# Will this change to a Trainium2 kernel pass its check?

The kernel runs 3 model parts in a row (w2v, aftf, olmo1) on the 8 cores of one Trainium2 chip. It is written with Tile and Bass and kept as a source tree under src/, which a build step joins into one file. The check builds it, runs it in the instruction-level simulator with the race detector on, and compares the outputs with a reference. The source before the change passes.

## The change

~~~diff
--- a/src/aftf/groups.py
+++ b/src/aftf/groups.py
@@ -1,7 +1,7 @@
 from types import SimpleNamespace
 from src.aftf.config import BA, BM, BUP, EPS, GA, GM, MINE
 ENTER = SimpleNamespace(T=MINE, at=0, z="zg2", h="x1_s", vec="vec2", gain=GA, bias=BA, banks=(4, 5))
-PROJECT = SimpleNamespace(T=MINE, mix="mix2_d", w=("wo2a", "wo2b"), bias_row=None, halves=(0, 2), xb="xC", x="xC", z="zg2", scratch="stg2", row=1, eps=EPS, after="bd2")
+PROJECT = SimpleNamespace(T=MINE, mix="mix2_d", w=("wo2a", "wo2b"), bias_row=None, sums=(0, 1), turned=(2, 3), turn="turnC", xb="xC", x="xC", z="zg2", scratch="stg2", row=1, eps=EPS, after="bd2")
 def stripe(h):
     return SimpleNamespace(
         T=32, at=32 * h, z="zg2", h=f"h2_s{h}", vec="vec2", gain=GM, bias=BM, banks=((4, 5), (0, 2))[h], hd=f"h2_d{h}", wup="wup2", hid=f"hid2_{h}", bup=BUP,
--- a/src/aftf/plan.py
+++ b/src/aftf/plan.py
@@ -20,6 +20,7 @@
     "rden": (114 * KB, (128, 512), F32, 10, 10),
     "mix2_s": (119 * KB, (128, 8, 64), BF16, 10, 12),
     "mix2_d": (120 * KB, (128, 8, 64), BF16, 10, 12),
+    "turnC": (115 * KB, (128, 2, 256), BF16, 12, 12),
     "xC": (110 * KB, (64, 1024), F32, 8, 15),
     "zg2": (205 * KB, (64, 1024), BF16, 8, 15),
     **{f"h2_s{h}": (124 * KB + 512 + 512 * h, (128, 8, 32), BF16, 12, 14) for h in range(2)},
--- a/src/common/project.py
+++ b/src/common/project.py
@@ -1,31 +1,37 @@
 from src.common import norms
 from src.common.section import section
 from src.common.types import ACTF, ALU
-def matmuls(K, p, loads=()):
-    nc, a, T = K.nc, K.A, p.T
-    mix, ws = a[p.mix], [a[n] for n in p.w]
+def run(K, p, loads=()):
+    nc, a, T, ident = K.nc, K.A, p.T, K.A["ident"]
+    mix, ws, turn, x, xb, sc = a[p.mix], [a[n] for n in p.w], a[p.turn], a[p.x], a[p.xb], a[p.scratch][0 : p.T, p.row, :]
     with section(K, "project_" + p.x) as s:
-        for half, bank in enumerate(p.halves):
-            ps, cols = a.bank(bank)[0:T, :], slice(512 * half, 512 * half + 512)
-            if p.bias_row:
-                nc.tensor.matmul(ps, lhsT=a["ones"][0:1, 0:T], rhs=a[p.bias_row][0:1, cols], start=True, stop=False)
-                s.last(s.pe, a["ones"], a[p.bias_row])
-            for r in range(8):
-                mm = nc.tensor.matmul(ps, lhsT=mix[:, r, :], rhs=ws[r * len(ws) // 8][:, r % (8 // len(ws)), cols], start=r == 0 and not p.bias_row, stop=r == 7)
-                if half == r == 0:
-                    K.stream.put(K, s, loads, s.pe.tick(mm))
-            s.free(s.pe.tick(mm), a.pair[bank // 2])
-        s.last(s.pe, mix, *ws)
-def statistics(K, p):
-    nc, a, T = K.nc, K.A, p.T
-    x, xb, sc = a[p.x], a[p.xb], a[p.scratch][0:T, p.row, :]
-    with section(K, "stats_" + p.x) as s:
-        for half, bank in enumerate(p.halves):
-            ps, cols = a.bank(bank), slice(512 * half, 512 * half + 512)
-            s.dve.wait(s.dve.tick(nc.vector.tensor_tensor(out=x[:, cols], in0=xb[:, cols], in1=ps[0:T, :], op=ALU.add)))
-            s.last(s.dve, a.pair[bank // 2])
+        copied = []
+        for half, (clock, copy) in enumerate(((s.dve, nc.vector.tensor_copy), (s.act, nc.scalar.copy))):
+            ps = a.bank(p.sums[half])[:, 0 : 4 * T]
+            for j in range(4):
+                out, cols = ps[:, T * j : T * j + T], slice(512 * half + 128 * j, 512 * half + 128 * j + 128)
+                if p.bias_row:
+                    nc.tensor.matmul(out, lhsT=a[p.bias_row][0:1, cols], rhs=a["ones"][0:1, 0:T], start=True, stop=False)
+                    s.last(s.pe, a["ones"], a[p.bias_row])
+                for r in range(8):
+                    w = ws[r * len(ws) // 8][:, r % (8 // len(ws)), cols]
+                    mm = nc.tensor.matmul(out, lhsT=w, rhs=mix[:, r, :], start=r == 0 and not p.bias_row, stop=r == 7)
+                    if half == j == r == 0:
+                        K.stream.put(K, s, loads, s.pe.tick(mm))
+            clock.wait(s.pe.tick(mm))
+            copied.append(clock.tick(copy(turn[:, half, :], ps)))
+            s.last(clock, turn, a.pair[p.sums[half] // 2])
+        for half in range(2):
+            ps, cols = a.half(p.turned[half])[0:T, 0:512], slice(512 * half, 512 * half + 512)
+            s.pe.wait(copied[half])
+            for j in range(4):
+                mm = nc.tensor.transpose(ps[:, 128 * j : 128 * j + 128], turn[:, half, T * j : T * j + T], ident[:, :])
+            s.dve.wait(s.pe.tick(mm))
+            s.dve.wait(s.dve.tick(nc.vector.tensor_tensor(out=x[:, cols], in0=xb[:, cols], in1=ps, op=ALU.add)))
+            s.last(s.dve, a.pair[p.turned[half] // 2])
             ready = s.dve.tick(nc.vector.bn_stats(out=sc[:, 2 + 6 * half : 8 + 6 * half], in_=x[:, cols]))
         norms.rstd(s, nc, sc, p.eps, a["power"][0:T, 0:1], norms.mean_var(s, nc, sc, ready))
+        s.last(s.pe, mix, turn, ident, *ws)
         s.last(s.dve, x, xb)
         s.last(s.pool, a["power"], a[p.scratch])
 def norm(K, p):
--- a/src/schedule.py
+++ b/src/schedule.py
@@ -39,8 +39,7 @@
         attend.steps(K, both, 12, rest, head=lambda s: w2v_enter.tiles(K, s))
         scatter(K, "mixA_d", "mixA_s")
         attend.steps(K, both, 3, rest, kept=attend.FLIPS, loads={0: olmo1_load.gate_up(K, "up_l0", "up_h0", "up_l1")})
-        project.matmuls(K, A)
-        project.statistics(K, A)
+        project.run(K, A)
         aftf_load.columns(K)
         project.norm(K, A)
         project.columns(K, A)
@@ -65,9 +64,8 @@
         project.columns(K, aftf_groups.ENTER)
         x1 = gather(K, "x1_d", "x1_s", later=True)
         enter.residual(K, a["yA"])
-        project.matmuls(K, B)
+        project.run(K, B)
         near.weigh(K)
-        project.statistics(K, B)
         near.flip(K)
         project.norm(K, B)
         project.columns(K, B)
@@ -79,8 +77,7 @@
         olmo1_fold.run(K, "gate", 0)
         tables.load(K, ACTF.Gelu_apprx_tanh)
         mlp.run(K, B, (0, 1), loads=aftf_load.late(K, 1))
-        project.matmuls(K, P, aftf_load.up(K) + aftf_load.down(K))
-        project.statistics(K, P)
+        project.run(K, P, aftf_load.up(K) + aftf_load.down(K))
         project.norm(K, P)
         mlp.run(K, B, (2,))
         for p in (C, D):
--- a/src/w2v/groups.py
+++ b/src/w2v/groups.py
@@ -4,7 +4,7 @@
 def names(g, banks):
     n = g.name
     return SimpleNamespace(
-        T=g.mine, mix=f"mix{n}_d", w=("wo1",), bias_row="bo1", halves=((0, 2), (6, 7))["AB".index(n)], xb=f"x{n}b", x="x" + n, z="zg", h=f"h{n}_s", scratch="stg1", row="AB".index(n), vec="vec1", gain=GM, bias=BM, eps=EPS,
+        T=g.mine, mix=f"mix{n}_d", w=("wo1",), bias_row="bo1", sums=((0, 1), (6, 7))["AB".index(n)], turned=((2, 3), (0, 1))["AB".index(n)], turn="turn" + n, xb=f"x{n}b", x="x" + n, z="zg", h=f"h{n}_s", scratch="stg1", row="AB".index(n), vec="vec1", gain=GM, bias=BM, eps=EPS,
         after="bd1", banks=banks, hd=f"h{n}_d", wup="wup1", hid="hid" + n, bup=BUP, wdn="wdn1", ps=f"p{n}_s", pd=f"p{n}_d", y="y" + n, at=0,
     )
 GROUP = {"A": names(A, (5, 7)), "B": names(B, (4, 5))}
--- a/src/w2v/plan.py
+++ b/src/w2v/plan.py
@@ -44,6 +44,8 @@
     **{f"pB_d{h}": (143 * KB + 6144 * h, (128, 8, 384), BF16, 11, 13) for h in range(2)},
     "yA": (193 * KB, (64, 1024), BF16, 8, 10),
     "yB": (195 * KB, (96, 1024), BF16, 13, 14),
+    "turnA": (112 * KB, (128, 2, 256), BF16, 4, 7),
+    "turnB": (119 * KB, (128, 2, 384), BF16, 8, 9),
     "rows0": (22 * KB, (1, 2304), BF16, 0, 0),
     "rows1": (27 * KB, (1, 2688), BF16, 0, 1),
     "vec0": (198 * KB + 576, (128, 18), F32, 0, 2),
~~~

## Review

The change swaps the operands of the projection matmuls, copies the sums into new tiles turnA, turnB and turnC, and transposes them back. The new tiles are placed by address in plan files. This read of src/w2v/plan.py asks which tiles share the bytes from 112 KB and 119 KB with turnA and turnB, and over which steps they live.

~~~text
$ cat -n src/w2v/plan.py | sed -n '1,80p'
1	from src.common.types import BF16, F32
2	KB = 1024
3	PLAN = {
4	    **{f"xt{t}": ((46 + 2 * t) * KB, (128, 1024), BF16, 0, 0) for t in range(5)},
5	    "xe1": (56 * KB, (80, 1024), BF16, 0, 0),
6	    "sq": (147 * KB + 512, (128, 4, 1024), BF16, 0, 0),
7	    "h0_s": (58 * KB, (128, 8, 80), BF16, 0, 1),
8	    "h0_0": (0, (128, 8, 640), BF16, 0, 2),
9	    "h0_1": (10 * KB, (128, 8, 640), BF16, 0, 2),
10	    "wq1": (121 * KB, (128, 8, 128), BF16, 0, 2),
11	    "wk1": (123 * KB, (128, 8, 128), BF16, 0, 2),
12	    "wv1": (125 * KB, (128, 8, 128), BF16, 0, 2),
13	    "vT": (190 * KB, (128, 640), BF16, 1, 2),
14	    "qA": (135 * KB, (128, 512), BF16, 0, 6),
15	    "qB": (136 * KB, (128, 768), BF16, 0, 6),
16	    "kT0": (137 * KB + 512, (128, 1280), BF16, 0, 6),
17	    "kT1": (156 * KB + 256, (128, 1280), BF16, 0, 7),
18	    "v": (140 * KB, (128, 10, 128), BF16, 0, 6),
19	    "p0": (142 * KB + 512, (128, 640), BF16, 2, 6),
20	    "p1": (142 * KB + 1792, (128, 640), BF16, 2, 6),
21	    "p2": (142 * KB + 3072, (128, 640), BF16, 2, 6),
22	    "p3": (142 * KB + 4352, (128, 640), BF16, 2, 6),
23	    **{f"pT{i}": ((181 * KB, 147 * KB + 512)[i // 2] + 4480 * (i % 2), (128, 5, 448), BF16, 2, 6) for i in range(4)},
24	    "wo1": (70 * KB, (128, 8, 1024), BF16, 0, 7),
25	    "wup1": (86 * KB, (128, 8, 512), BF16, 0, 9),
26	    "wdn1": (94 * KB, (128, 4, 1024), BF16, 0, 11),
27	    "xA": (102 * KB, (64, 1024), F32, 0, 8),
28	    "xB": (106 * KB, (96, 1024), F32, 0, 13),
29	    "xAb": (110 * KB, (64, 1024), BF16, 0, 5),
30	    "xBb": (195 * KB, (96, 1024), BF16, 0, 9),
31	    "mixA_s": (114 * KB, (128, 8, 64), BF16, 2, 4),
32	    "mixA_d": (115 * KB, (128, 8, 64), BF16, 0, 4),
33	    "mixB_s": (116 * KB, (128, 8, 96), BF16, 3, 7),
34	    "mixB_d": (117 * KB + 512, (128, 8, 96), BF16, 0, 7),
35	    "hA_s": (121 * KB, (128, 8, 64), BF16, 4, 6),
36	    "hB_s": (122 * KB, (128, 8, 96), BF16, 7, 9),
37	    "hA_d": (127 * KB, (128, 8, 512), BF16, 0, 6),
38	    "hB_d": (143 * KB, (128, 8, 768), BF16, 7, 9),
39	    "hidA": (159 * KB, (128, 4, 512), BF16, 6, 6),
40	    "hidB": (159 * KB, (128, 4, 768), BF16, 9, 11),
41	    **{f"pA_s{h}": (165 * KB + 4096 * h, (128, 8, 256), BF16, 6, 7) for h in range(2)},
42	    **{f"pA_d{h}": (173 * KB + 4096 * h, (128, 8, 256), BF16, 0, 8) for h in range(2)},
43	    **{f"pB_s{h}": (181 * KB + 6144 * h, (128, 8, 384), BF16, 12, 13) for h in range(2)},
44	    **{f"pB_d{h}": (143 * KB + 6144 * h, (128, 8, 384), BF16, 11, 13) for h in range(2)},
45	    "yA": (193 * KB, (64, 1024), BF16, 8, 10),
46	    "yB": (195 * KB, (96, 1024), BF16, 13, 14),
47	    "rows0": (22 * KB, (1, 2304), BF16, 0, 0),
48	    "rows1": (27 * KB, (1, 2688), BF16, 0, 1),
49	    "vec0": (198 * KB + 576, (128, 18), F32, 0, 2),
50	    "vec1": (197 * KB, (128, 40), F32, 0, 13),
51	    "bo1": (66 * KB, (1, 1024), BF16, 0, 7),
52	    "bd1": (68 * KB, (96, 1024), BF16, 0, 13),
53	    "st1": (62 * KB + 512, (128, 6, 16), F32, 0, 1),
54	    "stg1": (197 * KB + 768, (128, 2, 16), F32, 4, 13),
55	    "att1": (63 * KB, (128, 22, 4), F32, 2, 6),
56	    "zg": (64 * KB, (96, 1024), BF16, 4, 7),
57	}
~~~

The third new tile, turnC, is placed at 115 KB with steps 12 to 12. This read of src/aftf/plan.py asks which tiles lie on those bytes and what their last two fields are.

~~~text
$ cat -n src/aftf/plan.py | sed -n '1,70p'
1	from src.common.types import BF16, F32
2	KB = 1024
3	PLAN = {
4	    "pos": (42 * KB, (128, 4, 512), BF16, 2, 9),
5	    "nearT": (156 * KB + 256, (128, 1280), BF16, 8, 10),
6	    "wq2": (22 * KB, (128, 8, 128), BF16, 6, 10),
7	    "wk2": (24 * KB, (128, 8, 128), BF16, 6, 10),
8	    "wv2": (20 * KB, (128, 8, 128), BF16, 6, 10),
9	    "wup2": (26 * KB, (128, 8, 512), BF16, 12, 14),
10	    "wdn2": (34 * KB, (128, 4, 1024), BF16, 12, 14),
11	    "wo2a": (165 * KB, (128, 4, 1024), BF16, 8, 12),
12	    "wo2b": (173 * KB, (128, 4, 1024), BF16, 9, 12),
13	    "x1_s": (123 * KB + 512, (128, 8, 64), BF16, 8, 10),
14	    "x1_d": (135 * KB, (128, 8, 512), BF16, 7, 10),
15	    "heT": (62 * KB, (128, 512), BF16, 10, 10),
16	    "hvT": (63 * KB, (128, 512), BF16, 10, 10),
17	    "sig": (64 * KB, (128, 512), BF16, 10, 10),
18	    "heN": (65 * KB, (128, 4, 128), BF16, 10, 10),
19	    "hvN": (66 * KB, (128, 4, 128), BF16, 10, 10),
20	    "rden": (114 * KB, (128, 512), F32, 10, 10),
21	    "mix2_s": (119 * KB, (128, 8, 64), BF16, 10, 12),
22	    "mix2_d": (120 * KB, (128, 8, 64), BF16, 10, 12),
23	    "xC": (110 * KB, (64, 1024), F32, 8, 15),
24	    "zg2": (205 * KB, (64, 1024), BF16, 8, 15),
25	    **{f"h2_s{h}": (124 * KB + 512 + 512 * h, (128, 8, 32), BF16, 12, 14) for h in range(2)},
26	    **{f"h2_d{h}": ((127 + 4 * h) * KB, (128, 8, 256), BF16, 10, 14) for h in range(2)},
27	    **{f"hid2_{h}": ((155 + 2 * h) * KB, (128, 4, 256), BF16, 14, 14) for h in range(2)},
28	    **{f"p2_{h}_s{j}": ((165 + 8 * h + 2 * j) * KB, (128, 8, 128), BF16, 14, 15) for h in range(2) for j in range(2)},
29	    **{f"p2_{h}_d{j}": ((169 + 8 * h + 2 * j) * KB, (128, 8, 128), BF16, 13, 15) for h in range(2) for j in range(2)},
30	    "y2": (42 * KB, (64, 1024), BF16, 15, 17),
31	    "bo2": (199 * KB, (64, 1024), BF16, 2, 8),
32	    "bd2": (201 * KB, (64, 1024), BF16, 2, 15),
33	    "vec2": (197 * KB + 160, (128, 40), F32, 0, 15),
34	    "rows20": (159 * KB, (1, 2432), BF16, 0, 5),
35	    "rows21": (165 * KB, (1, 2560), BF16, 0, 5),
36	    "stg2": (197 * KB + 512, (128, 3, 16), F32, 4, 15),
37	    "negmax": (198 * KB + 512, (128, 8), F32, 0, 10),
38	    "bkrow": (198 * KB + 128, (1, 128), BF16, 0, 10),
39	}
~~~

turnB at 119 KB covers 1536 bytes, so it reaches into mix2_d at 120 KB. The order of calls in src/schedule.py decides what precedes each projection on each engine. This read asks which calls stand between the old matmuls and statistics.

~~~text
$ cat -n src/schedule.py | sed -n '1,80p'
1	from src.aftf import enter, mix, near
2	from src.aftf import groups as aftf_groups
3	from src.aftf import load as aftf_load
4	from src.aftf import plan as aftf_plan
5	from src.common import arena, consts, exchange, finish, mlp, project, stores, tables, warm
6	from src.common.context import Kernel
7	from src.common.types import ACTF
8	from src.olmo1 import down, gateup
9	from src.olmo1 import enter as olmo1_enter
10	from src.olmo1 import fold as olmo1_fold
11	from src.olmo1 import load as olmo1_load
12	from src.olmo1 import plan as olmo1_plan
13	from src.w2v import attend, load, qkv
14	from src.w2v import enter as w2v_enter
15	from src.w2v import config as w2v
16	from src.w2v import plan as w2v_plan
17	from src.w2v.groups import GROUP
18	PLAN = {**consts.PLAN, **w2v_plan.PLAN, **aftf_plan.PLAN, **olmo1_plan.PLAN}
19	def run(tc, ins, outs):
20	    nc = tc.nc
21	    with nc.sbuf_tensor("arena", [128, arena.SIZE // 4], arena.F32) as slab:
22	        K = Kernel(tc, ins, outs, arena.Arena(nc, slab, PLAN))
23	        with tc.manual_schedule():
24	            stages(K)
25	def stages(K):
26	    a, load_ = K.A, K.stream.issue
27	    A, B, (C, D), P = GROUP["A"], GROUP["B"], aftf_groups.STRIPES, aftf_groups.PROJECT
28	    load_(K, "first", load.first(K))
29	    load.entered(K)
30	    consts.make(K)
31	    qkv.zeros(K)
32	    load_(K, "late_rows", load.late_rows(K) + aftf_load.rows(K))
33	    K.read_rank()
34	    with exchange.round_of(K, 5, "h0_1", "mixA_d", "hA_d", "pA_d0", "pA_d1"):
35	        w2v_enter.rows_first(K)
36	        gather(K, "h0_1", "h0_s")
37	        both = attend.Attend(K, (w2v.A, w2v.B))
38	        rest = qkv.Rest(K, load.project(K) + load.kept(K) + load.up(K) + load.down(K) + load.after(K) + aftf_load.positions(K) + aftf_load.after(K) + olmo1_load.vectors(K))
39	        attend.steps(K, both, 12, rest, head=lambda s: w2v_enter.tiles(K, s))
40	        scatter(K, "mixA_d", "mixA_s")
41	        attend.steps(K, both, 3, rest, kept=attend.FLIPS, loads={0: olmo1_load.gate_up(K, "up_l0", "up_h0", "up_l1")})
42	        project.matmuls(K, A)
43	        project.statistics(K, A)
44	        aftf_load.columns(K)
45	        project.norm(K, A)
46	        project.columns(K, A)
47	        gather(K, "hA_d", "hA_s")
48	        attend.steps(K, both, 5, rest)
49	        tables.load(K, ACTF.Gelu_apprx_tanh)
50	        olmo1_load.cast(K)
51	        mlp.run(K, A, range(4), range(4), dve=False, loads=olmo1_load.gate_up(K, "up_h1") + aftf_load.early(K) + olmo1_load.gate_up(K, "gate_l0"))
52	        olmo1_fold.run(K, "up", 0)
53	        olmo1_fold.run(K, "up", 1)
54	        scatter(K, "pA_d0", "pA_s0")
55	        project.bias(K, A)
56	        mlp.run(K, A, downs=range(4, 8), dve=False)
57	        pA = scatter(K, "pA_d1", "pA_s1", later=True)
58	        attend.steps(K, both, 6, rest, loads={4: aftf_load.late(K, 0)})
59	        pA()
60	    with exchange.round_of(K, 6, "mixB_d", "x1_d", "hB_d", "mix2_d", "h2_d0", "h2_d1"):
61	        scatter(K, "mixB_d", "mixB_s")
62	        finish.run(K, A, ("stg2", 0))
63	        warm.run(K, 9)
64	        enter.run(K, a["yA"])
65	        project.columns(K, aftf_groups.ENTER)
66	        x1 = gather(K, "x1_d", "x1_s", later=True)
67	        enter.residual(K, a["yA"])
68	        project.matmuls(K, B)
69	        near.weigh(K)
70	        project.statistics(K, B)
71	        near.flip(K)
72	        project.norm(K, B)
73	        project.columns(K, B)
74	        x1()
75	        gather(K, "hB_d", "hB_s")
76	        project.bias(K, B)
77	        mix.run(K, olmo1_load.gate_up(K, "gate_h0"))
78	        scatter(K, "mix2_d", "mix2_s")
79	        olmo1_fold.run(K, "gate", 0)
80	        tables.load(K, ACTF.Gelu_apprx_tanh)
~~~

src/schedule.py imports arena from src/common and builds it with the joined plan. This read asks how the arena shares bytes between tiles, and what it does with the last two fields of a plan entry.

~~~text
$ cat -n src/common/arena.py | sed -n '1,60p'
1	from src.common.types import BF16, F32
2	SIZE = 207 * 1024
3	PAIRS = 4
4	ROOT = {"y0_root": [1280, 1024], "y1_root0": [256, 1024], "y1_root1": [256, 1024], "y2_root": [256, 2048]}
5	def width(shape, dtype):
6	    n = 4 if dtype == F32 else 2
7	    for d in shape[1:]:
8	        n *= d
9	    return n
10	def check(plan):
11	    rows = [(o, o + width(s, t), a, b, n) for n, (o, s, t, a, b) in plan.items()]
12	    for i, (lo, hi, a, b, n) in enumerate(rows):
13	        assert hi <= SIZE and lo % 32 == 0, f"{n} ends at {hi}"
14	        for lo2, hi2, a2, b2, n2 in rows[:i]:
15	            assert hi <= lo2 or hi2 <= lo or b < a2 or b2 < a, f"{n} and {n2} share bytes in stages {max(a, a2)}..{min(b, b2)}"
16	class Arena:
17	    def __init__(self, nc, slab, plan):
18	        check(plan)
19	        base = nc.lookup_mloc(slab).addr
20	        self.t = {n: nc.alloc_sbuf_tensor_at(n, list(s), t, offset=base + o) for n, (o, s, t, _, _) in plan.items()}
21	        for name, shape in ROOT.items():
22	            self.t[name] = nc.dram_tensor(name, shape, BF16)
23	        self.pair = [nc.alloc_psum_tensor(f"pair{i}", [128, 2, 512], F32) for i in range(PAIRS)]
24	    def __getitem__(self, name):
25	        return self.t[name]
26	    def bank(self, i):
27	        return self.pair[i // 2][:, i % 2, :]
28	    def half(self, i):
29	        return self.pair[i // 2][:, i % 2, :].bitcast(BF16)
~~~

The rounds in src/schedule.py name mixB_d, x1_d, hB_d and mix2_d together at line 60. This read asks when a peer may write into a destination tile after a round is opened.

~~~text
$ cat -n src/common/exchange.py | sed -n '1,80p'
1	from contextlib import contextmanager
2	from concourse import mybir
3	from concourse.replica_groups import get_cc_xor_peer_info
4	from src.common.section import whole
5	from src.common.types import CORES, GROUPS
6	@contextmanager
7	def round_of(K, transfers, *filled):
8	    outs = [whole(K.A[n]) for n in filled]
9	    with K.tc.collective(replica_groups=GROUPS, shared_outs=outs, sems=transfers) as cc:
10	        K.round = (cc, iter(cc.sems))
11	        yield
12	        assert next(K.round[1], None) is None, "the round has transfers left"
13	def send(K, dst, src, later, **how):
14	    cc, sems = K.round
15	    arrived = next(sems)
16	    with K.nc.named_scope("send_" + src.tensor.name):
17	        inc = cc.remote_dma_broadcast_einops(dst, src, remote_sem=arrived, **how)
18	        if later:
19	            return lambda: cc.wait_inc(arrived, inc, acquire=[dst], block_collective=True)
20	        cc.wait_inc(arrived, inc, acquire=[dst])
21	def gather(K, dst, src, later=False):
22	    flat = src if len(src.shape) == 2 else src.rearrange("p k t -> p (k t)")
23	    return send(K, dst, flat, later, repeat="R p c -> S p R c")
24	def scatter(K, dst, src, later=False):
25	    return send(K, dst, src, later, rearrange="R p S c -> S p R c")
26	def to_root(K, dst, parts, queue):
27	    cc, sems = K.round
28	    arrived = next(sems)
29	    for place, src in parts(0):
30	        queue.dma_start(out=place, in_=src)
31	    for arm in K.tc.SwitchCoreId([mybir.EngineType.Pool], n=128):
32	        rank = arm.logical % CORES
33	        if rank:
34	            peer = get_cc_xor_peer_info(arm.logical, rank)
35	            for place, src in parts(rank):
36	                cc.remote_dma(place, src, remote_sem=arrived, pid=peer.peer_pid, routing_id=peer.peer_routing_id, dma_engine_mask=peer.peer_dma_mask)
37	        else:
38	            masks = [get_cc_xor_peer_info(arm.logical + r, r).peer_dma_mask for r in range(1, CORES)]
39	            cc.wait_entry_barrier(synchronizes=[whole(dst)])
40	            cc.wait_inc(arrived, len(parts(0)) * sum(m.bit_count() for m in masks), acquire=[whole(dst)])
~~~

Both the old and the new projection use section, s.last and the clocks. This read of src/common/section.py asks what these record and which waits a later section gets from them.

~~~text
$ cat -n src/common/section.py | sed -n '1,80p'
1	from contextlib import contextmanager
2	ENGINES = ("tensor", "scalar", "vector", "gpsimd")
3	def whole(t):
4	    return t[tuple(slice(None) for _ in t.shape)]
5	class Clock:
6	    def __init__(self, section, engine, sem):
7	        self.section, self.engine, self.sem, self.n, self.seen = section, engine, sem, 0, {}
8	    def tick(self, step):
9	        step.then_inc(self.sem, 1)
10	        self.n += 1
11	        return self, self.n
12	    def wait(self, *marks):
13	        for clock, n in marks:
14	            if clock.section is self.section and self.seen.get(clock, 0) < n:
15	                self.seen[clock] = n
16	                self.engine.wait_ge(clock.sem, n)
17	class Section:
18	    def __init__(self, nc, sems, done):
19	        self.done, self.at_end, self.loads = done, {}, {}
20	        self.sp = Clock(self, nc.sync, None)
21	        self.clocks = [Clock(self, getattr(nc, e), sem) for e, sem in zip(ENGINES, sems)]
22	        self.pe, self.act, self.dve, self.pool = self.clocks
23	    def free(self, mark, *tensors):
24	        self.done.setdefault((mark[0].sem, mark[1]), []).extend(map(whole, tensors))
25	    def last(self, clock, *tensors):
26	        for t in tensors:
27	            self.at_end[clock, t.name] = t
28	    def close(self):
29	        for (clock, _), t in self.at_end.items():
30	            self.free((clock, clock.n), t)
31	        for c in self.clocks:
32	            if c.n:
33	                self.done.setdefault((c.sem, c.n), [])
34	@contextmanager
35	def section(K, name):
36	    done = {}
37	    with K.nc.named_scope(name), K.tc.tile_critical(name=name, done=done):
38	        s = Section(K.nc, K.sems, done)
39	        yield s
40	        s.close()
~~~

The plan check at src/common/arena.py line 15 accepts shared bytes where the stage ranges are disjoint, and turnB ends in stage 9 while mix2_d starts in stage 10. mix2_d is a shared output of the round of line 60. This search asks where the library defines shared_outs, wait_inc and the entry barrier.

~~~text
$ grep -rnE 'shared_outs|def wait_inc|entry_barrier|block_collective' lib/concourse
(library or docs, not printed)
~~~

The search in lib/concourse/tile.py showed wait_inc at line 727. This read asks whether a wait that is not blocking executes anything on Pool.

~~~text
$ cat -n lib/concourse/tile.py | sed -n '727,806p'
(library or docs, not printed)
~~~

By the docstring of wait_inc, a wait on one of the block's own semaphores (not a kept one) without block_collective executes nothing itself. The wait for hB_d at line 75 of src/schedule.py is of this kind, so its marker likely does not hold the later mix2_s send. This search asks which tiles the mixing step reads and writes and which engines do it.

~~~text
$ grep -rnE . src/aftf/mix.py
1:from src.aftf.config import BQ, BV
2:from src.aftf.near import columns
3:from src.common.section import section
4:from src.common.types import ACTF, ALU, AX
5:def project(K, s, bank, w, bias_row=None):
6:    nc, a = K.nc, K.A
7:    x = a["x1_d"][:, :, :].rearrange("p r (k h i) -> p k h r i", k=8, h=2)
8:    ps = a.bank(bank)
9:    if bias_row is not None:
10:        nc.tensor.matmul(ps, lhsT=bias_row, rhs=a["ones"][:, :], start=True, stop=False)
11:    for k in range(8):
12:        step = nc.tensor.matmul(ps, lhsT=a[w][:, k, :], rhs=x[:, k], start=k == 0 and bias_row is None, stop=k == 7)
13:    return ps, s.pe.tick(step)
14:def flip(K, s, ps, src, dst, ready, clock, copy):
15:    nc = K.nc
16:    s.pe.wait(ready)
17:    for r in range(4):
18:        step = nc.tensor.transpose(ps[:, 128 * r : 128 * r + 128], src[:, 128 * r : 128 * r + 128], K.A["ident"][:, :])
19:    clock.wait(s.pe.tick(step))
20:    return clock.tick(copy(dst[:, :, :], ps.rearrange("p (r f) -> p r f", r=4)))
21:def weigh(K, s, bank, src, ready):
22:    nc = K.nc
23:    s.pe.wait(ready)
24:    for r in range(4):
25:        out, near = K.A.bank(bank)[:, 128 * r : 512], K.A["nearT"][:, columns(r)]
26:        step = nc.tensor.matmul(out, lhsT=src[:, r, :], rhs=near, start=r == 0, stop=r == 3, skip_group_check=True)
27:    return s.pe.tick(step)
28:def run(K, loads=()):
29:    nc, a = K.nc, K.A
30:    vec, m = a["vec2"], a["negmax"]
31:    heT, hvT, sig, heN, hvN, rden = (a[n] for n in ("heT", "hvT", "sig", "heN", "hvN", "rden"))
32:    with section(K, "mix") as s:
33:        k, full = project(K, s, 0, "wk2", a["bkrow"][:, :])
34:        s.dve.wait(full)
35:        top = s.dve.tick(nc.vector.tensor_reduce(out=m[:, 4:5], in_=k, axis=AX.X, op=ALU.max, negate=True))
36:        s.act.wait(top)
37:        heavy = s.act.tick(nc.scalar.activation(out=heT[:, :], in_=k, func=ACTF.Exp, bias=m[:, 4:5], scale=1.0))
38:        v, full = project(K, s, 1, "wv2")
39:        s.dve.wait(full, heavy)
40:        both = s.dve.tick(nc.vector.scalar_tensor_tensor(out=hvT[:, :], in0=v, scalar=vec[:, BV : BV + 1], in1=heT[:, :], op0=ALU.add, op1=ALU.mult))
(60 lines in all)
~~~

Between the projection of B and its norm the schedule runs near.weigh and near.flip. This search of their file asks which PSUM banks and which tiles they use, and so whether the moved statistics change their waits.

~~~text
$ grep -rnE . src/aftf/near.py
1:from src.common.section import section
2:from src.common.types import ACTF, ALU, AX
3:def columns(r):
4:    start = (0, 512, 896, 1152)[r]
5:    return slice(start, start + 512 - 128 * r)
6:def weigh(K):
7:    nc, a = K.nc, K.A
8:    pos, m = a["pos"], a["negmax"]
9:    with section(K, "near") as s:
10:        for t in range(4):
11:            s.act.wait(s.dve.tick(nc.vector.tensor_reduce(out=m[:, t : t + 1], in_=pos[:, t, :], axis=AX.X, op=ALU.max, negate=True)))
12:            ready = s.act.tick(nc.scalar.activation(out=pos[:, t, :], in_=pos[:, t, :], func=ACTF.Exp, bias=m[:, t : t + 1], scale=1.0))
13:            diag = pos[:, t, 128 * t : 128 * t + 128]
14:            s.pool.wait(ready)
15:            s.pool.tick(nc.gpsimd.affine_select(out=diag, in_=diag, pattern=[[-1, 128]], compare_op=ALU.is_ge, fill=0.0, base=0, channel_multiplier=1))
16:        s.last(s.act, m)
17:        s.last(s.pool, pos)
18:def flip(K):
19:    nc, a = K.nc, K.A
20:    pos, nearT = a["pos"], a["nearT"]
21:    with section(K, "near_flip") as s:
22:        emptied = []
23:        for r in range(4):
24:            ps = a.half(6 + r % 2)
25:            s.pe.wait(*emptied[r - 2 : r - 1])
26:            for t in range(r, 4):
27:                step = nc.tensor.transpose(ps[:, 128 * t : 128 * t + 128], pos[:, t, 128 * r : 128 * r + 128], a["ident"][:, :])
28:            s.act.wait(s.pe.tick(step))
29:            emptied.append(s.act.tick(nc.scalar.copy(nearT[:, columns(r)], ps[:, 128 * r : 512])))
30:        s.last(s.pe, pos, a["ident"])
31:        s.last(s.act, nearT, a.pair[3])
~~~

This read of the collective's later part, to which the search in lib/concourse/tile.py also pointed, asks what the signal waits for before peers may send.

~~~text
$ cat -n lib/concourse/tile.py | sed -n '940,1015p'
(library or docs, not printed)
~~~

Line 7 of mix.py reads x1_d. This read asks whether the rest of the mix, up to mix2_s, needs hB_d.

~~~text
$ cat -n src/aftf/mix.py | sed -n '40,62p'
40	        both = s.dve.tick(nc.vector.scalar_tensor_tensor(out=hvT[:, :], in0=v, scalar=vec[:, BV : BV + 1], in1=heT[:, :], op0=ALU.add, op1=ALU.mult))
41	        he = flip(K, s, a.half(3)[:, 0:512], heT, heN, heavy, s.dve, nc.vector.tensor_copy)
42	        hv = flip(K, s, a.half(0)[:, 0:512], hvT, hvN, both, s.act, nc.scalar.copy)
43	        nc.scalar.activation(out=a["warm"][:, :], in_=a["power"][:, :], func=ACTF.Sigmoid)
44	        s.dve.wait(weigh(K, s, 4, heN, he))
45	        part = s.dve.tick(nc.vector.reciprocal(rden[:, :], a.bank(4)))
46	        q, full = project(K, s, 2, "wq2")
47	        K.stream.put(K, s, loads, full)
48	        s.act.wait(full)
49	        gate = s.act.tick(nc.scalar.activation(out=sig[:, :], in_=q, func=ACTF.Sigmoid, bias=vec[:, BQ : BQ + 1], scale=1.0))
50	        s.dve.wait(part, gate)
51	        part = s.dve.tick(nc.vector.tensor_tensor(out=rden[:, :], in0=rden[:, :], in1=sig[:, :], op=ALU.mult))
52	        s.dve.wait(weigh(K, s, 5, hvN, hv), part)
53	        dst = a["mix2_s"][:, :, :].rearrange("p s (h i) -> p h s i", h=2)
54	        for h in range(2):
55	            two = lambda t: t[:, 256 * h : 256 * h + 256].rearrange("p (s i) -> p s i", i=32)
56	            step = nc.vector.tensor_tensor(out=dst[:, h], in0=two(rden), in1=two(a.bank(5)), op=ALU.mult)
57	        s.dve.tick(step)
58	        s.last(s.pe, a["x1_d"], a["wk2"], a["wv2"], a["wq2"], a["bkrow"], a["ones"], a["ident"], a["nearT"])
59	        s.last(s.dve, heT, hvT, sig, heN, hvN, rden, a["mix2_s"], vec, m, *a.pair[0:3])
60	        s.last(s.act, heT, hvN, sig, vec, m, a["warm"], a["power"], a.pair[0], a.pair[1])
~~~

Lines 28 to 57 of mix.py show no use of hB_d, so nothing read links the arrival of hB_s to the send of mix2_s. The check is to answer whether the overlap of turnB with mix2_d is reported as a race between a peer's landing and the local accesses of turnB.

## Verdict

1. The change copies transposed sums to turnA, turnB or turnC and turns them back on PE.
2. PSUM: Section.last frees each pair after the final tick of its clock. Groups in a bank run in sequence. Statistics moved ahead of near.weigh, which uses no bank. Closed.
3. turnA covers 112 to 113 KB in stages 4 to 7; xAb ends at 112 KB and xC starts in stage 8. turnC covers 115 to 116 KB in stage 12; rden there is in stage 10. Closed on the plans read.
4. turnB covers 128 x 2 x 384 in BF16: 1536 bytes a partition, 119 to 120.5 KB. mix2_d starts at 120 KB. arena.check accepts this, since stages 8 to 9 end before 10.
5. mix2_d is a shared output of the round opened at schedule.py line 60, before project.run(K, B). The opening signal cannot cover the later uses of turnB.
6. A peer needs x1_d before its mix; x1_s is sent at line 66, ahead of turnB. The wait for hB_d (line 75) is not blocking and executes nothing, and mix.py lines 28 to 60 read no hB_d. So nothing read orders a peer's mix2_s landing after this core's copies and transposes of turnB. Before the change, those bytes were unused then.
7. This weighs most: likely a data race at 120 to 120.5 KB. The detector's rule for remote landings was not read and stays open.

Forecast: data race.

## The check

~~~text
tile_stack_w2v_aftf_olmo1.py: 39 modules, 1456 lines
E   concourse.bass_interp.WorkerRaceCondition: Worker process crashed during simulation: 1 (exit code 1), 2 (exit code 1), 3 (exit code 1), 4 (exit code 1), 5 (exit code 1), 6 (exit code 1), 7 (exit code 1), 8 (exit code 1)
E   Worker 1 raised bass_rust.RaceCondition: Multi-core race on timed_kernel/mix2_d_183: prior op issued by core 0, current op issued by core 1 (detected on core 0)
E   WRITE(timed_kernel/mix2_d_183) without proper synchronization with prior op READ(timed_kernel/turnB_154) which is core 0 PE instruction #790, but this WRITE is only synchronized with core 0 PE instructions through #711.
E   Prior Instruction I-1902 :  PE Matmult out=[dt.bfloat16@pair0_set+1280:[[2048, 96], [1, 128]]] in=[dt.bfloat16@timed_kernel/ident_94_set:[[128, 128], [1, 128]], dt.bfloat16@timed_kernel/turnB_154_set+576:[[768, 128], [1, 96]]] start_tensor_calc=True stop_tensor_calc=True is_transpose=True tile_size=(128, 128) tile_position=(0, 0)  layer=timed_kernel/project_xB
E   Current Instruction I-2090 :  PL RemoteDMABroadcastHostgenTriggerAnt wait:S[Activation_88]>=1 out=[dt.bfloat16@timed_kernel/mix2_d_183_set:[[512, 128], [1, 512]]] in=[dt.bfloat16@timed_kernel/mix2_s_182_set:[[512, 128], [1, 512]]] contiguous_bytes=128 remote_sem=113 remote_sem_name=collective_0_88 local_sem_update=SyncUpdate(sync_type='semaphore', id=128, ant_name='DMAHOSTGEN2_88', update_mode='sem-add-imm', update_value=16, update_reg=None) src_stride_d=128 src_stride_i=262144 src_stride_j=0 dst_stride_s=128 dst_stride_i=262144 dst_stride_j=0 dim_i=128 dim_j=1 dst_shared=False cce=0 cce_dtype=0 replica_group_size=8 port_peer_only=False  layer=timed_kernel/send_timed_kernel/mix2_s_182
E   Prior READ AP: PhysicalAccessPattern(ap=[[768, 128], [1, 96]], offset=576, dtype=dt.bfloat16, dynamic_ap_info=None, memref='timed_kernel/turnB_154', memsetref='timed_kernel/turnB_154_set', shape_register=None, bass_ap=None)
E   Current WRITE AP: PhysicalAccessPattern(ap=[[512, 128], [1, 64]], offset=64, dtype=dt.bfloat16, dynamic_ap_info=None, memref='timed_kernel/mix2_d_183', memsetref='timed_kernel/mix2_d_183_set', shape_register=None, bass_ap=None)
E   Shadow view of prior READ:1283
E   Shadow view of current WRITE:1456
E   Prior Instruction Traceback:
E     File "test_sim_stack_w2v_aftf_olmo1.py", line 1161, in test_tile_stack_w2v_aftf_olmo1
E       _rtest()
E     File "test_sim_stack_w2v_aftf_olmo1.py", line 867, in test_tile_stack_w2v_aftf_olmo1
E       _ret = tile_stack_w2v_aftf_olmo1_kernel(tc, ins, outs)
E     File "src/main.py:6, in tile_stack_w2v_aftf_olmo1_kernel
E       schedule__run(tc, ins, outs)
E     File "src/schedule.py:24, in schedule__run
E       schedule__stages(K)
E     File "src/schedule.py:67, in schedule__stages
E       common_project__run(K, B)
E     File "src/common/project.py:28, in common_project__run
E       mm = nc.tensor.transpose(ps[:, 128 * j : 128 * j + 128], turn[:, half, T * j : T * j + T], ident[:, :])
E   Current Instruction Traceback:
E     File "test_sim_stack_w2v_aftf_olmo1.py", line 1161, in test_tile_stack_w2v_aftf_olmo1
E       _rtest()
E     File "test_sim_stack_w2v_aftf_olmo1.py", line 867, in test_tile_stack_w2v_aftf_olmo1
E       _ret = tile_stack_w2v_aftf_olmo1_kernel(tc, ins, outs)
E     File "src/main.py:6, in tile_stack_w2v_aftf_olmo1_kernel
E       schedule__run(tc, ins, outs)
E     File "src/schedule.py:24, in schedule__run
E       schedule__stages(K)
E     File "src/schedule.py:76, in schedule__stages
E       schedule__scatter(K, "mix2_d", "mix2_s")
E     File "src/schedule.py:138, in schedule__scatter
E       return common_exchange__scatter(K, K.A[dst][:, :, :], K.A[src][:, :, :], later)
E     File "src/common/exchange.py:25, in common_exchange__scatter
E       return common_exchange__send(K, dst, src, later, rearrange="R p S c -> S p R c")
E     File "src/common/exchange.py:17, in common_exchange__send
E       inc = cc.remote_dma_broadcast_einops(dst, src, remote_sem=arrived, **how)
E     File "concourse/tile.py", line 989, in remote_dma_broadcast_einops
E     File "concourse/bass.py", line 830, in remote_dma_broadcast_einops
E   (The other workers' errors are in this exception's `raised`, and on stderr.)
1 failed
~~~

## Finding the cause

The output answers that the detector reports the overlap: core 1's WRITE of mix2_d against core 0's PE READ of turnB. The plans read show 114 KB to 115.5 KB unused in stages 8 and 9, below mixB_s at 116 KB. This run asks whether the kernel passes with turnB at 114 KB.

The detector names core 1's send of mix2_s (schedule.py line 78 before the change, 76 in the traceback) as a WRITE of mix2_d, unordered with core 0's PE transpose that reads turnB in project_xB. The plan line of turnB sets it off: 119 KB plus 128 x 2 x 384 in BF16, 1536 bytes a partition, ends at 120.5 KB, while mix2_d starts at 120 KB. mix2_d is announced as a shared output at line 60, ahead of project.run(K, B). A peer sends after x1_d has arrived, and the send of x1_s is traced ahead of that projection; the wait for hB_d executes nothing on Pool and the mix does not read hB_d. The stage ranges 8 to 9 and 10 to 12 hide this from arena.check.

~~~diff
--- a/src/w2v/plan.py
+++ b/src/w2v/plan.py
@@ -45,7 +45,7 @@
     "yA": (193 * KB, (64, 1024), BF16, 8, 10),
     "yB": (195 * KB, (96, 1024), BF16, 13, 14),
     "turnA": (112 * KB, (128, 2, 256), BF16, 4, 7),
-    "turnB": (119 * KB, (128, 2, 384), BF16, 8, 9),
+    "turnB": (114 * KB, (128, 2, 384), BF16, 8, 9),
     "rows0": (22 * KB, (1, 2304), BF16, 0, 0),
     "rows1": (27 * KB, (1, 2688), BF16, 0, 1),
     "vec0": (198 * KB + 576, (128, 18), F32, 0, 2),
~~~

The kernel likely passes. turnB then covers 114 to 115.5 KB, where mixA_s and mixA_d end in stage 4, rden starts in stage 10 and turnC in stage 12; no destination of the round of line 60 lies there. The rounding of the sums to BF16 is likely within the tolerance.

~~~text
tile_stack_w2v_aftf_olmo1.py: 39 modules, 1456 lines
Relative error of output 0 in the simulator: 3.752e-03
Relative error of output 1 in the simulator: 5.040e-03
Relative error of output 2 in the simulator: 6.097e-03
1 passed
~~~

## Why

In src/w2v/plan.py the change placed turnB at 119 KB. Its 2 x 384 BF16 values take 1536 bytes a partition, so it reached 120.5 KB, over the start of mix2_d at 120 KB. The round that lists mix2_d as a shared output opens ahead of the projection of B (src/schedule.py line 60 before the change). The first run raised RaceCondition: core 1's send of mix2_s wrote mix2_d, synchronized with core 0's PE only through #711, while the transpose reading turnB was #790. The stage ranges, 8 to 9 and 10 to 12, let arena.check accept the overlap. The last patch only moved turnB to 114 KB, and that version passed.

To carry away: in these runs, turnB, a projection tile used inside the open round on bytes of mix2_d, raced.

Read before the verdict: src/w2v/plan.py:1-80, src/aftf/plan.py:1-70, src/schedule.py:1-80, src/common/arena.py:1-60, src/common/exchange.py:1-80, src/common/section.py:1-80, lib/concourse/tile.py:727-806, lib/concourse/tile.py:940-1015, src/aftf/mix.py:40-62.
